# Will this change to a Trainium2 kernel pass its check?

The kernel runs 4 model parts in a row (moonenc, mixerb, ret350, qwenmoe) on the 8 cores of one Trainium2 chip. It is written with Tile and Bass and kept as a source tree under src/, which a build step joins into one file. The check builds it, runs it in the instruction-level simulator with the race detector on, and compares the outputs with a reference. The source before the change passes.

## The change

~~~diff
--- a/src/qwenmoe/attention.py
+++ b/src/qwenmoe/attention.py
@@ -1,44 +1,74 @@
 from src.common import vectors
 from src.common.base import ACT, ALU, AX, BF16, F32
 from src.qwenmoe.config import HEADS, TOKENS
-BLOCKS = ((0, 0), (1, 0), (1, 1))
-def scores(k, h):
-    nc, qT, kT = k.nc, k.buf("qw.qT"), k.buf("qw.kT")
-    rows = slice(64 * h, 64 * (h + 1))
-    ps = k.bank(3 + h, (128, 2, TOKENS), F32)
-    for j in range(2):
-        n, own = 128 * (j + 1), slice(128 * j, 128 * (j + 1))
+TURNS = ((0, 0), (1, 0), (1, 1))
+TILES = [(h, j) for h in range(HEADS) for j in range(2)]
+NAMES = ("scored", "topped", "lit", "inverted", "scaled", "turned", "copied0", "copied1", "mixed", "out")
+class Attention:
+    def __init__(self, k):
+        self.k, self.nc = k, k.nc
+        self.qT, self.kT, self.v, self.top, self.sum, self.p, self.pT, self.mixT = (k.buf("qw." + n) for n in ("qT", "kT", "v", "max", "sum", "p", "pT", "mixT"))
+        self.ident, self.mask = k.buf("ident"), k.buf("qw.mask")
+        self.scores = [k.bank(b, (128, TOKENS), F32) for b in (2, 3, 4, 7)]
+        self.flat, self.out = ([k.bank(b + h, s, d) for h in range(HEADS)] for b, s, d in ((5, (128, 3, 128), BF16), (0, (128, TOKENS), F32)))
+        self.sem = {n: k.signal("qwen_" + n) for n in NAMES}
+    def done(self):
+        lists = {
+            ("scored", 4): [self.qT, self.kT, self.mask],
+            ("topped", 4): self.scores,
+            ("lit", 4): [*self.scores, self.top],
+            ("inverted", 2): [self.sum],
+            ("scaled", 4): [self.p, self.sum],
+            ("turned", 2): [self.p, self.ident],
+            ("copied0", 1): [self.flat[0], self.pT],
+            ("copied1", 1): [self.flat[1], self.pT],
+            ("mixed", 2): [self.v, self.pT],
+            ("out", 2): [*self.out, self.mixT, self.k.buf("columns")],
+        }
+        return {(self.sem[n], count): [t[:] for t in tiles] for (n, count), tiles in lists.items()}
+    def score(self, i, h, j):
+        nc, ps, n, own = self.nc, self.scores[i], 128 * (j + 1), slice(128 * j, 128 * (j + 1))
+        rows = slice(64 * h, 64 * (h + 1))
         for s in range(2):
-            nc.tensor.matmul(ps[:, j, 0:n], lhsT=qT[rows, s, own], rhs=kT[rows, s, 0:n], start=s == 0, stop=False, skip_group_check=True)
-        nc.tensor.matmul(ps[:, j, own], lhsT=k.buf("ident")[:], rhs=k.buf("qw.mask")[:], start=False, stop=True, skip_group_check=True)
-        nc.vector.tensor_reduce(k.buf("qw.max")[:, h, j : j + 1], ps[:, j, 0:n], axis=AX.X, op=ALU.max, negate=True)
-    return ps
-def weights(k, h, ps):
-    nc, p, total = k.nc, k.buf("qw.p"), k.buf("qw.sum")
-    for j in range(2):
-        n = 128 * (j + 1)
-        nc.scalar.activation(p[:, h, j, 0:n], ps[:, j, 0:n], ACT.Exp, bias=k.buf("qw.max")[:, h, j : j + 1], accum_out=total[:, h, j : j + 1])
-    nc.vector.reciprocal(total[:, h, :], total[:, h, :])
-    for j in range(2):
-        n = 128 * (j + 1)
-        nc.vector.tensor_scalar(p[:, h, j, 0:n], p[:, h, j, 0:n], total[:, h, j : j + 1], None, op0=ALU.mult)
-def mixed(k, h):
-    nc, p, pT, v = k.nc, k.buf("qw.p"), k.buf("qw.pT"), k.buf("qw.v")
-    ps = k.bank(5 + h, (128, 3, 128), BF16)
-    for b, (j, i) in enumerate(BLOCKS):
-        nc.tensor.transpose(ps[:, b, :], p[:, h, j, 128 * i : 128 * (i + 1)], k.buf("ident")[:])
-    nc.vector.tensor_copy(pT[:, h], ps[:])
-    out = k.bank(h, (128, TOKENS), F32)
-    cols = slice(128 * h, 128 * (h + 1))
-    nc.tensor.matmul(out[:], lhsT=v[:, 0, cols], rhs=pT[:, h, 0:2].rearrange("p b t -> p (b t)"), start=True, stop=False, skip_group_check=True)
-    nc.tensor.matmul(out[:, 128:], lhsT=v[:, 1, cols], rhs=pT[:, h, 2], start=False, stop=True, skip_group_check=True)
-    nc.scalar.activation(k.buf("qw.mixT")[:, h], out[:], ACT.Identity, bias=vectors.columns(k, "qwenmoe_b_v")[:, h : h + 1])
+            nc.tensor.matmul(ps[:, 0:n], lhsT=self.qT[rows, s, own], rhs=self.kT[rows, s, 0:n], start=s == 0, stop=False, skip_group_check=True)
+        nc.tensor.matmul(ps[:, own], lhsT=self.ident[:], rhs=self.mask[:], start=False, stop=True, skip_group_check=True).then_inc(self.sem["scored"], 1)
+        nc.vector.wait_ge(self.sem["scored"], i + 1)
+        nc.vector.tensor_reduce(self.top[:, h, j : j + 1], ps[:, 0:n], axis=AX.X, op=ALU.max, negate=True).then_inc(self.sem["topped"], 1)
+        nc.scalar.wait_ge(self.sem["topped"], i + 1)
+        nc.scalar.activation(self.p[:, h, j, 0:n], ps[:, 0:n], ACT.Exp, bias=self.top[:, h, j : j + 1], accum_out=self.sum[:, h, j : j + 1]).then_inc(self.sem["lit"], 1)
+    def scale(self, h):
+        nc = self.nc
+        nc.vector.wait_ge(self.sem["lit"], 2 * (h + 1))
+        nc.vector.reciprocal(self.sum[:, h, :], self.sum[:, h, :]).then_inc(self.sem["inverted"], 1)
+        nc.vector.wait_ge(self.sem["inverted"], h + 1)
+        for j in range(2):
+            p = self.p[:, h, j, 0 : 128 * (j + 1)]
+            nc.vector.tensor_scalar(p, p, self.sum[:, h, j : j + 1], None, op0=ALU.mult).then_inc(self.sem["scaled"], 1)
+    def turn(self, h):
+        nc = self.nc
+        nc.tensor.wait_ge(self.sem["scaled"], 2 * (h + 1))
+        for b, (j, i) in enumerate(TURNS):
+            last = nc.tensor.transpose(self.flat[h][:, b, :], self.p[:, h, j, 128 * i : 128 * (i + 1)], self.ident[:])
+        last.then_inc(self.sem["turned"], 1)
+        engine, copy = ((nc.scalar, nc.scalar.copy), (nc.vector, nc.vector.tensor_copy))[h]
+        engine.wait_ge(self.sem["turned"], h + 1)
+        copy(self.pT[:, h], self.flat[h][:]).then_inc(self.sem[f"copied{h}"], 1)
+    def mix(self, h):
+        nc, out, cols = self.nc, self.out[h], slice(128 * h, 128 * (h + 1))
+        nc.tensor.wait_ge(self.sem[f"copied{h}"], 1)
+        nc.tensor.matmul(out[:], lhsT=self.v[:, 0, cols], rhs=self.pT[:, h, 0:2].rearrange("p b t -> p (b t)"), start=True, stop=False, skip_group_check=True)
+        nc.tensor.matmul(out[:, 128:], lhsT=self.v[:, 1, cols], rhs=self.pT[:, h, 2], start=False, stop=True, skip_group_check=True).then_inc(self.sem["mixed"], 1)
+        nc.scalar.wait_ge(self.sem["mixed"], h + 1)
+        bias = vectors.columns(self.k, "qwenmoe_b_v")[:, h : h + 1]
+        nc.scalar.activation(self.mixT[:, h], out[:], ACT.Identity, bias=bias).then_inc(self.sem["out"], 1)
 def emit(k):
-    ps = [scores(k, h) for h in range(HEADS)]
-    for h in range(HEADS):
-        weights(k, h, ps[h])
-    for h in range(HEADS):
-        mixed(k, h)
+    a = Attention(k)
+    with k.tc.tile_critical(name="qwen_attention", done=a.done()):
+        for i, (h, j) in enumerate(TILES):
+            a.score(i, h, j)
+        for step in (a.scale, a.turn, a.mix):
+            for h in range(HEADS):
+                step(h)
     flat = lambda n: k.buf(n)[:].rearrange("p h t -> p (h t)")
     k.exchange.gather(k.buf("qw.mixall")[:].rearrange("p r h t -> p r (h t)"), flat("qw.mixT"), "R p f -> S p R f")
 
--- a/src/ret350/retention.py
+++ b/src/ret350/retention.py
@@ -1,28 +1,39 @@
 from src.common.base import ALU, F32
 from src.common.kernel import LOG_EXP
-from src.common.matmul import accumulate
 from src.ret350.config import BLOCKS, HALF, KSCALE, TOKENS
+ORDER = (2, 3, 0, 1)
+OUT = ((2, ORDER[:2]), (3, ORDER[:2]), (0, ORDER), (1, ORDER))
+NAMES = ("fed", "faded", "mixed", "measured", "copied")
+def halves(t):
+    return t.rearrange("p (m u h) -> p u m h", u=2, h=2)
 def emit(k):
     nc = k.nc
-    qT, kT, v, pT, mix, stats = (k.buf("rt." + n) for n in ("qT", "kT", "v", "pT", "mix", "stats"))
-    parts = lambda t: t.rearrange("p (m u h) -> p u m h", u=2, h=2)
-    for u in (2, 3, 0, 1):
-        ps, fade = k.bank(u, (128, TOKENS), F32), k.buf("rt.fade")[:, u % 2, :]
-        own = slice(u, None, BLOCKS)
-        if u >= 2:
-            accumulate(nc, ps[:], [(kT[:, s, own], qT[:, s, :]) for s in range(2)])
-            nc.vector.scalar_tensor_tensor(pT[:, u, :], ps[:], KSCALE, fade, op0=ALU.mult, op1=ALU.mult)
-        else:
-            half = ps[:, 0 : TOKENS // 2]
-            accumulate(nc, half, [(kT[:, s, own], parts(qT[:, s, :])[:, 0]) for s in range(2)])
-            nc.vector.scalar_tensor_tensor(parts(pT[:, u, :])[:, 0], half.rearrange("p (m h) -> p m h", h=2), KSCALE, parts(fade)[:, 1], op0=ALU.mult, op1=ALU.mult)
+    qT, kT, v, pT, mix, stats, fade = (k.buf("rt." + n) for n in ("qT", "kT", "v", "pT", "mix", "stats", "fade"))
+    scores = {u: k.bank(u, (128, TOKENS), F32) for u in ORDER}
+    out = [k.bank(4 + u, (128, HALF), F32) for u in range(BLOCKS)]
+    fed, faded, mixed, measured, copied = (k.signal("ret_" + n) for n in NAMES)
+    done = {(fed, BLOCKS): [qT, kT], (faded, BLOCKS): [fade, *scores.values()], (mixed, BLOCKS): [pT, v], (measured, BLOCKS): [stats, *out], (copied, BLOCKS): [mix, *out]}
+    with k.tc.tile_critical(name="retention", done={key: [t[:] for t in tiles] for key, tiles in done.items()}):
+        for i, u in enumerate(ORDER):
+            for s in range(2):
+                q = qT[:, s, :] if u >= 2 else halves(qT[:, s, :])[:, 0]
+                ps = scores[u][:] if u >= 2 else scores[u][:, 0 : TOKENS // 2]
+                last = nc.tensor.matmul(ps, lhsT=kT[:, s, u::BLOCKS], rhs=q, start=s == 0, stop=s == 1)
+            last.then_inc(fed, 1)
+            nc.vector.wait_ge(fed, i + 1)
+            table = fade[:, u % 2, :]
+            args = (pT[:, u, :], ps, table) if u >= 2 else (halves(pT[:, u, :])[:, 0], ps.rearrange("p (m h) -> p m h", h=2), halves(table)[:, 1])
+            nc.vector.scalar_tensor_tensor(args[0], args[1], KSCALE, args[2], op0=ALU.mult, op1=ALU.mult).then_inc(faded, 1)
+        for i, (block, seen) in enumerate(OUT):
+            nc.tensor.wait_ge(faded, len(seen))
+            for n, u in enumerate(seen):
+                last = nc.tensor.matmul(out[block][:], lhsT=pT[:, u, block::BLOCKS], rhs=v[:, u, :], start=n == 0, stop=n == len(seen) - 1)
+            last.then_inc(mixed, 1)
+            nc.vector.wait_ge(mixed, i + 1)
+            nc.vector.bn_stats(stats[:, block, :], out[block][:]).then_inc(measured, 1)
+            nc.scalar.wait_ge(measured, i + 1)
+            nc.scalar.copy(mix[:, block, :], out[block][:]).then_inc(copied, 1)
     k.table(LOG_EXP)
-    for b, seen in ((1, (2, 3)), (0, (2, 3, 0, 1))):
-        ps = k.bank(4 + b, (128, 2, HALF), F32)
-        for h in range(2):
-            accumulate(nc, ps[:, h, :], [(pT[:, u, 2 * b + h :: BLOCKS], v[:, u, :]) for u in seen])
-            nc.vector.bn_stats(stats[:, 2 * b + h, :], ps[:, h, :])
-        nc.scalar.copy(mix[:, 2 * b : 2 * b + 2, :], ps[:])
     k.exchange.scatter(k.buf("rt.statsall")[:], stats[:], "R (S a) u c -> S (u a) R c")
     k.exchange.scatter(k.buf("rt.mixall")[:], mix[:], "R (S a) u c -> S (u a) R c")
     k.warm(14, 3)
~~~

## Review

The change replaces Tile-ordered attention and retention code with two tile_critical blocks that carry their own semaphores. Which lines of src/ define or use tile_critical, signal, bank and done?

~~~text
$ grep -rnE 'tile_critical|def signal|\.signal\(|def bank|\.bank\(|done=' src
src/qwenmoe/start.py:6:        ps = k.bank(7, (128, 2, 128), BF16)
src/qwenmoe/attention.py:8:    ps = k.bank(3 + h, (128, 2, TOKENS), F32)
src/qwenmoe/attention.py:27:    ps = k.bank(5 + h, (128, 3, 128), BF16)
src/qwenmoe/attention.py:31:    out = k.bank(h, (128, TOKENS), F32)
src/qwenmoe/out_proj.py:9:        ps = k.bank(2 + u, (128, COLS), F32)
src/qwenmoe/qkv.py:9:        ps = k.bank(j, (128, 2, TOKENS), F32)
src/qwenmoe/qkv.py:22:    ps, cols = k.bank(2, (128, 2, COLS), F32), slice(2 * COLS, 3 * COLS)
src/mixerb/channel_mlp.py:10:    ps = k.bank(4, (128, CC, ROWS), F32)
src/mixerb/channel_norm.py:15:    px = k.bank(6, (128, CC, ROWS), F32)
src/mixerb/channel_norm.py:18:    ps = k.bank(7, (128, KC, ROWS), BF16)
src/mixerb/token_mix.py:11:    ps = k.bank(0, (128, TC, PER_CORE), F32)
src/mixerb/token_mix.py:22:        ps = k.bank(1 + g, (ROWS, 4, PER_CORE), F32)
src/ret350/start.py:6:        ps = k.bank(7 - i, (128, 4, 128), BF16)
src/ret350/mlp.py:17:    ps = k.bank(4, shape, F32)
src/ret350/gate.py:16:        ps = k.bank(4 + h, (128, 4, ROWS), F32)
src/ret350/out_proj.py:6:    ps = k.bank(0, (128, KC, ROWS), F32)
src/ret350/retention.py:10:        ps, fade = k.bank(u, (128, TOKENS), F32), k.buf("rt.fade")[:, u % 2, :]
src/ret350/retention.py:21:        ps = k.bank(4 + b, (128, 2, HALF), F32)
src/ret350/qkvg.py:9:        banks = [k.bank(2 * j + s, (128, TOKENS), F32) for s in range(2)]
src/ret350/qkvg.py:17:        ps = k.bank(4 + u, (128, 2 * HALF), F32)
src/common/arena.py:53:    def bank(self, first, shape, dtype):
src/common/stream.py:48:        with self.tc.tile_critical(name="load_" + names[0].replace(".", "_"), done={(sem, DMA_INC * len(todo)): [self.arena.get(n)[:] for n in names]}) as section:
src/common/mlp.py:19:    banks = [k.bank(BANKS[g], (128, part.stop - part.start, rows), F32) for g, part in enumerate(parts)]
src/common/mlp.py:20:    fed, summed, lit, over = (k.signal("mlp_" + n) for n in ("fed", "summed", "lit", "over"))
src/common/mlp.py:26:    with k.tc.tile_critical(name="mlp", done=done):
src/common/hand_over.py:4:    ps = k.bank(bank, (rows, chunks, 128), BF16)
src/common/vectors.py:27:    ps = k.bank(bank, (128, COUNT), BF16)
src/common/norms.py:22:    ps = k.bank(bank, (128, n), F32)
src/common/kernel.py:13:    def bank(self, first, shape, dtype):
src/common/kernel.py:14:        return self.arena.bank(first, shape, dtype)
src/common/kernel.py:18:        zeros, ps = self.buf("zeros"), self.bank(bank, (128, 512), F32)
src/moonenc/norm.py:9:    ps = k.bank(7, (KP, KC, ROWS), BF16)
src/moonenc/mlp.py:13:    y = k.bank(5, (ROWS, WIDTH), F32)
src/moonenc/attention.py:12:        self.sets = [k.bank(2 * i, (128, 2, 512), F32) for i in range(3)]
src/moonenc/attention.py:13:        self.flat, self.mix = k.bank(6, (128, 128), BF16), k.bank(7, (128, BLOCKS, VPAD), F32)
src/moonenc/attention.py:14:        self.sem = {n: k.signal("attn_" + n) for n in NAMES}
src/moonenc/attention.py:69:    with k.tc.tile_critical(name="attention", done=a.done()):
src/moonenc/out_proj.py:8:    ps = k.bank(7, (KP, KC, ROWS), BF16)
src/moonenc/out_proj.py:12:    y = k.bank(0, (ROWS, WIDTH), F32)
src/moonenc/qkv.py:11:        ps = k.bank(n, (ROWS, WIDTH), F32)
(41 lines in all)
~~~

The grep listed arena.py line 53 as the definition of bank. How are banks and buffers placed?

~~~text
$ cat -n src/common/arena.py | sed -n '1,80p'
1	from dataclasses import dataclass
2	from src.common.base import PSUM, nbytes
3	SBUF_BYTES = 205 * 1024
4	BANK_BYTES = 2048
5	BANKS = 8
6	ALIGN = 64
7	@dataclass(frozen=True)
8	class Buf:
9	    name: str
10	    shape: tuple
11	    dtype: object
12	    first: str
13	    last: str
14	    @property
15	    def size(self):
16	        n = nbytes(self.dtype)
17	        for d in self.shape[1:]:
18	            n *= d
19	        return -(-n // ALIGN) * ALIGN
20	def solve(bufs, stages):
21	    at = {s: i for i, s in enumerate(stages)}
22	    placed, offsets = [], {}
23	    for b in sorted(bufs, key=lambda b: (-b.size, at[b.first])):
24	        assert b.name not in offsets and at[b.first] <= at[b.last], b
25	        taken = sorted((o, o + p.size) for o, p in placed if at[p.first] <= at[b.last] and at[b.first] <= at[p.last])
26	        offset = 0
27	        for low, high in taken:
28	            if offset + b.size <= low:
29	                break
30	            offset = max(offset, high)
31	        placed.append((offset, b))
32	        offsets[b.name] = offset
33	    return offsets, max(o + p.size for o, p in placed)
34	class Arena:
35	    def __init__(self, tc, stack, bufs, stages):
36	        self.bufs = {b.name: b for b in bufs}
37	        self.stages = stages
38	        self.offsets, self.used = solve(bufs, stages)
39	        assert self.used <= SBUF_BYTES, f"the plan needs {self.used} of {SBUF_BYTES} bytes"
40	        self.sbuf = stack.enter_context(tc.tile_pool(name="arena", bufs=1))
41	        self.psum = stack.enter_context(tc.tile_pool(name="banks", bufs=1, space=PSUM))
42	        self.stage = stages[0]
43	        self.live, self.count = {}, 0
44	    def enter(self, stage):
45	        self.stage = stage
46	    def get(self, name):
47	        b, at = self.bufs[name], self.stages.index
48	        assert at(b.first) <= at(self.stage) <= at(b.last), f"{name} used in {self.stage}, planned {b.first}..{b.last}"
49	        if name not in self.live:
50	            tag = name.replace(".", "_")
51	            self.live[name] = self.sbuf.tile(list(b.shape), b.dtype, name=tag, tag=tag, offset=self.offsets[name])
52	        return self.live[name]
53	    def bank(self, first, shape, dtype):
54	        self.count += 1
55	        tag = f"bank{first}_{self.count}"
56	        return self.psum.tile(list(shape), dtype, name=tag, tag=tag, offset=first * BANK_BYTES)
~~~

arena.py lines 53 to 56 give each bank call a new PSUM tile at offset first times 2048. Which pages in docs/ describe tile_critical and its done argument?

~~~text
$ grep -rnE 'tile_critical|critical section|done=' docs
(library or docs, not printed)
~~~

The docs grep pointed to programming-models/02-tile.md lines 118 to 160 for critical sections and done, and says values count from the entry. What exactly does the section wait for at entry, and what does each done key promise about a tile?

~~~text
$ cat -n docs/trainium-docs/programming-models/02-tile.md | sed -n '114,180p'
(library or docs, not printed)
~~~

Lines 137 to 180 of 02-tile.md say that with done= Tile holds a body instruction back until earlier uses of the tensors it touches are over, that counts start from the section's entry, and that the kernel orders the body's instructions against each other. Hazards to settle: banks 2, 7, 0, 1 and 4 to 7 shared with older tiles, PE row-tile order, accum_out completion, SBUF lifetimes, semaphores. Where are the buffers of qw.attn planned, by first and last stage?

~~~text
$ grep -rnE 'Buf\(|\("?(qw|rt)\.|stages|"(ident|columns|zeros)"' src
src/qwenmoe/norm.py:6:    nc, sq, r, mine = k.nc, k.buf("qw.sq"), k.buf("qw.r"), k.buf("qw.hTm")
src/qwenmoe/norm.py:13:    k.exchange.gather(k.buf("qw.hT")[:].rearrange("p r c t -> p r (c t)"), mine[:].rearrange("p c t -> p (c t)"), "R p f -> S p R f")
src/qwenmoe/norm.py:16:    nc, x2 = k.nc, k.buf("qw.x2")
src/qwenmoe/norm.py:19:    k.exchange.scatter(k.buf("qw.xcols")[:], x2[:], "R (u a) (S c) -> S (R a) u c", a=BLOCK)
src/qwenmoe/start.py:10:                nc.tensor.transpose(ps[rows, c, :], k.buf("qw.tables")[:, i, c, :], k.buf("ident")[:])
src/qwenmoe/start.py:12:            nc.scalar.mul(k.buf("qw.turns")[:, j, i, :], ps[:].rearrange("p c t -> p (c t)"), scale)
src/qwenmoe/start.py:14:    out = k.buf("qw.mask")
src/qwenmoe/plan.py:11:        Buf("qw.raw", (128, 2 * KC, 3 * COLS), BF16, LOAD, FOLD),
src/qwenmoe/plan.py:12:        Buf("qw.fold", (128, 2, 3 * COLS), F32, FOLD, FOLD),
src/qwenmoe/plan.py:13:        Buf("qw.w", (128, KC, 3 * COLS), BF16, FOLD, "qw.qkv"),
src/qwenmoe/plan.py:14:        Buf("qw.wo", (128, OC, COLS), BF16, OUT, "qw.out"),
src/qwenmoe/plan.py:15:        Buf("qw.tables", (128, 2, 2, 64), BF16, LOAD, "rt.mlp"),
src/qwenmoe/plan.py:16:        Buf("qw.turns", (128, 2, 2, TOKENS), BF16, "rt.mlp", "qw.qkv"),
src/qwenmoe/plan.py:17:        Buf("qw.mask", (128, 128), BF16, "rt.mlp", "qw.attn"),
src/qwenmoe/plan.py:18:        Buf("qw.sq", (128, KC, ROWS), BF16, "qw.norm", "qw.norm"),
src/qwenmoe/plan.py:19:        Buf("qw.r", (128, ROWS), F32, "qw.norm", "qw.norm"),
src/qwenmoe/plan.py:20:        Buf("qw.hTm", (128, KC, ROWS), BF16, "qw.norm", "qw.qkv"),
src/qwenmoe/plan.py:21:        Buf("qw.hT", (128, CORES, KC, ROWS), BF16, "rt.core", "qw.qkv"),
src/qwenmoe/plan.py:22:        Buf("qw.hV", (128, KC, TOKENS), BF16, "qw.qkv", "qw.qkv"),
src/qwenmoe/plan.py:23:        Buf("qw.x2", (ROWS, WIDTH), BF16, "qw.qkv", "qw.attn"),
src/qwenmoe/plan.py:24:        Buf("qw.xcols", (128, BLOCKS, COLS), BF16, "rt.core", "qw.out"),
src/qwenmoe/plan.py:25:        Buf("qw.work", (128, 4, TOKENS), F32, "qw.qkv", "qw.qkv"),
src/qwenmoe/plan.py:26:        Buf("qw.qT", (128, 2, TOKENS), BF16, "qw.qkv", "qw.attn"),
src/qwenmoe/plan.py:27:        Buf("qw.kT", (128, 2, TOKENS), BF16, "qw.qkv", "qw.attn"),
src/qwenmoe/plan.py:28:        Buf("qw.v", (128, 2, COLS), BF16, "qw.qkv", "qw.attn"),
src/qwenmoe/plan.py:29:        Buf("qw.max", (128, HEADS, 2), F32, "qw.attn", "qw.attn"),
src/qwenmoe/plan.py:30:        Buf("qw.sum", (128, HEADS, 2), F32, "qw.attn", "qw.attn"),
src/qwenmoe/plan.py:31:        Buf("qw.p", (128, HEADS, 2, TOKENS), BF16, "qw.attn", "qw.attn"),
src/qwenmoe/plan.py:32:        Buf("qw.pT", (128, HEADS, 3, 128), BF16, "qw.attn", "qw.attn"),
src/qwenmoe/plan.py:33:        Buf("qw.mixT", (128, HEADS, TOKENS), BF16, "qw.attn", "qw.out"),
src/qwenmoe/plan.py:34:        Buf("qw.mixall", (128, CORES, HEADS, TOKENS), BF16, "rt.core", "qw.out"),
src/qwenmoe/plan.py:35:        Buf("qw.y", (128, BLOCKS, COLS), BF16, "qw.out", "qw.out"),
src/qwenmoe/plan.py:36:        Buf("qw.yall", (128, BLOCKS, CORES * COLS), BF16, "rt.core", "end"),
src/qwenmoe/plan.py:43:    small = [Load("qw.tables", (slice(None), i), rows(g(n))) for i, n in enumerate(("cos", "sin"))]
src/qwenmoe/plan.py:46:        Group(LOAD, [Load("qw.raw", cols(j), rows(g("w_" + n)), 1024) for j, n in enumerate("qkv")]),
src/qwenmoe/plan.py:47:        Group(OUT, [Load("qw.wo", whole, rows(g("w_o")))]),
src/qwenmoe/attention.py:6:    nc, qT, kT = k.nc, k.buf("qw.qT"), k.buf("qw.kT")
src/qwenmoe/attention.py:13:        nc.tensor.matmul(ps[:, j, own], lhsT=k.buf("ident")[:], rhs=k.buf("qw.mask")[:], start=False, stop=True, skip_group_check=True)
src/qwenmoe/attention.py:14:        nc.vector.tensor_reduce(k.buf("qw.max")[:, h, j : j + 1], ps[:, j, 0:n], axis=AX.X, op=ALU.max, negate=True)
src/qwenmoe/attention.py:17:    nc, p, total = k.nc, k.buf("qw.p"), k.buf("qw.sum")
(214 lines in all)
~~~

plan.py lines 29 to 33 begin qw.max, qw.sum, qw.p, qw.pT and qw.mixT in qw.attn, and qw.qT, qw.kT, qw.v and qw.mask end there, so later buffers can take the same bytes. How does Tile order tiles that share bytes through offset= in a pool?

~~~text
$ grep -rnE 'offset=|same bytes|share bytes|overlap(s|ping)? (tile|bytes|slot)' docs/trainium-docs/programming-models/02-tile.md
(library or docs, not printed)
~~~

Line 48 of 02-tile.md says the first write of an offset tile waits for the last use of tiles written earlier on those bytes; the order of stages is a separate matter. How does main.py call the stages?

~~~text
$ grep -rnE '.*' src/main.py
1:from contextlib import ExitStack
2:from src import schedule
3:def input_shard_spec() -> dict[str, tuple]:
4:    return dict(schedule.SHARDS)
5:def tile_stack_moonenc_mixerb_ret350_qwenmoe_kernel(tc, ins: dict, outs: list) -> None:
6:    whole = lambda t: t[(slice(None),) * len(t.shape)]
7:    with ExitStack() as stack:
8:        schedule.run(tc, stack, {name: whole(t) for name, t in ins.items()}, [whole(t) for t in outs])
~~~

main.py hands over to schedule.run. In which order does schedule.py trace the stages?

~~~text
$ grep -rnE '.*' src/schedule.py
1:from src.common import consts, hand_over, rank0, vectors
2:from src.common.arena import Arena, Buf
3:from src.common.base import BF16, CORES, ENGINE
4:from src.common.fold import fold
5:from src.common.kernel import LOG_EXP, Kernel
6:from src.common.stream import Group, Stream
7:from src.mixerb import channel_mlp, channel_norm, norm, plan as mixer_plan, start as mixer_start, token_mix
8:from src.moonenc import attention, mlp, out_proj, plan as moon_plan, qkv, start as moon_start
9:from src.qwenmoe import attention as qwen_attention, norm as qwen_norm, out_proj as qwen_out, plan as qwen_plan, qkv as qwen_qkv, start as qwen_start
10:from src.ret350 import gate, mlp as ret_mlp, norm as ret_norm, out_proj as ret_out, plan as ret_plan, qkvg, retention, start as ret_start
11:STAGES = ["setup", *moon_plan.STAGES, *mixer_plan.STAGES, *ret_plan.STAGES, *qwen_plan.STAGES, "end"]
12:SHARDS = ret_plan.SHARDS | qwen_plan.SHARDS
13:ORDERED = {ENGINE.PE, ENGINE.Activation, ENGINE.DVE, ENGINE.Pool, ENGINE.SP}
14:def all_bufs():
15:    hand = [
16:        Buf("y0", (80, 416), BF16, "mx.norm", "qw.attn"),
17:        Buf("y1T", (128, 6, 80), BF16, "mx.chan", "rt.out"),
18:        Buf("y1", (80, 768), BF16, "rt.qkvg", "qw.attn"),
19:        Buf("y2T", (128, 8, 64), BF16, "rt.mlp", "qw.qkv"),
20:        Buf("y2", (64, 1024), BF16, "qw.qkv", "qw.out"),
21:    ]
22:    shared = consts.bufs("setup", "end") + vectors.bufs("m0.attn", "qw.attn") + hand
23:    return shared + moon_plan.bufs() + mixer_plan.bufs() + ret_plan.bufs() + qwen_plan.bufs()
24:def steps(k, ins, outs):
25:    nc = k.nc
26:    every = [nc.dram_tensor(f"y{i}all", [CORES, rows, n], BF16)[:, :, :] for i, (rows, n) in enumerate(((80, 416), (80, 768), (64, 1024)))]
27:    meet = lambda *names, also=(), more=0: k.exchange.meet([*(k.buf(n)[:] for n in names), *also], len(names) + len(also) + more)
28:    send = lambda i: rank0.send(k, every[i], k.buf(f"y{i}")[:], every[i])
29:    store = lambda i, first, blocks: rank0.store_rows(k, outs[i], every[i], k.buf(f"y{i}")[:], first, blocks)
30:    def setup():
31:        k.table(LOG_EXP)
32:        moon_start.load_rows(k)
33:        consts.make(k)
34:        meet("m0.all", "m0.mix")
35:        moon_start.pads(k)
36:    def late_setup():
37:        mixer_start.load_rows(k)
38:        vectors.make(k, 5)
39:        ret_start.tables(k)
40:        mixer_start.reorder(k)
(88 lines in all)
~~~

The first 40 lines of schedule.py show the setup steps. What are the remaining steps, and what does ORDERED on line 13 impose?

~~~text
$ cat -n src/schedule.py | sed -n '40,88p'
40	        mixer_start.reorder(k)
41	    def ret_fold():
42	        for _ in fold(k, k.buf("rt.w"), k.buf("rt.raw"), vectors.columns(k, "ret350_g_a"), 6, 2, [k.buf("rt.fold")[:]]):
43	            pass
44	    def qwen_fold():
45	        work = [k.buf("qw.fold")[:, i] for i in range(2)]
46	        for _ in fold(k, k.buf("qw.w"), k.buf("qw.raw"), vectors.columns(k, "qwenmoe_g_a"), 8, 8, work):
47	            pass
48	    def ret_mlp_and_fold():
49	        ps = ret_mlp.emit(k)
50	        qwen_start.mask(k)
51	        qwen_fold()
52	        ret_mlp.finish(k, ps)
53	        qwen_start.tables(k)
54	    out = {"setup": [setup]}
55	    for i in range(2):
56	        for s, f in (("qkv", qkv.emit), ("attn", attention.emit), ("out", out_proj.emit), ("mlp", mlp.emit)):
57	            out[f"m{i}.{s}"] = [lambda f=f, i=i: f(k, i)]
58	    out["m0.qkv"] += [lambda: moon_start.tables(k), lambda: ret_start.gaps(k), lambda: consts.make_late(k)]
59	    out["m0.attn"] += [lambda: meet("m1.all", "m1.mix")]
60	    out["m1.qkv"] += [late_setup]
61	    out["m1.attn"] += [lambda: ret_start.fade(k), lambda: meet("mx.hch", "mx.tmall", also=[every[0]])]
62	    out["mx.norm"] = [lambda: norm.emit(k)]
63	    out["mx.tok"] = [lambda: token_mix.emit(k), lambda: send(0), lambda: meet("rt.hT", "rt.sgall", "rt.statsall", "rt.mixall", also=[every[1]])]
64	    out["mx.cnorm"] = [lambda: channel_norm.emit(k)]
65	    out["mx.chan"] = [lambda: channel_mlp.emit(k)]
66	    out["rt.norm"] = [lambda: ret_norm.emit(k), ret_fold]
67	    out["rt.qkvg"] = [lambda: qkvg.emit(k), lambda: hand_over.tokens_first(k, k.buf("y1")[:], k.buf("y1T")[:], 6, nc.scalar.copy)]
68	    out["rt.core"] = [lambda: retention.emit(k), lambda: send(1), lambda: meet("qw.hT", "qw.xcols", "qw.mixall", "qw.yall", also=[every[2]], more=1)]
69	    out["rt.out"] = [lambda: gate.emit(k), lambda: ret_out.emit(k)]
70	    out["rt.mlp"] = [ret_mlp_and_fold]
71	    out["qw.norm"] = [lambda: qwen_norm.emit(k)]
72	    out["qw.qkv"] = [lambda: hand_over.tokens_first(k, k.buf("y2")[:], k.buf("y2T")[:], 3, nc.scalar.copy), lambda: qwen_qkv.emit(k), lambda: qwen_norm.residual(k), lambda: send(2)]
73	    out["qw.attn"] = [lambda: store(0, 0, 5), lambda: store(1, 0, 5), lambda: store(2, 128, 4), lambda: qwen_attention.emit(k)]
74	    out["qw.out"] = [lambda: qwen_out.emit(k), lambda: qwen_out.store(k)]
75	    return out
76	def run(tc, stack, ins, outs):
77	    arena = Arena(tc, stack, all_bufs(), STAGES)
78	    groups = moon_plan.groups(ins) + [Group("m0.attn", vectors.loads(ins))] + mixer_plan.groups(ins) + ret_plan.groups(ins, qwen_plan.groups(ins))
79	    k = Kernel(tc, ins, outs, arena, Stream(tc, arena, groups))
80	    todo = steps(k, ins, outs)
81	    stack.enter_context(tc.manual_schedule(engines=ORDERED))
82	    for stage in STAGES:
83	        arena.enter(stage)
84	        with tc.nc.named_scope(stage):
85	            for step in todo.get(stage, ()):
86	                step()
87	            k.stream.pump(stage)
88	    k.exchange.leave()
~~~

schedule.py line 81 keeps the five engines in traced order, so both sections run at their traced place. Open hazards include whether the increment on an activation with accum_out covers the qw.sum write. Does activation with accum_out give one instruction, so that lit covers qw.sum, and what does transpose return?

~~~text
$ grep -rnE 'def (activation|copy|transpose|bn_stats|tensor_reduce|reciprocal|alloc_semaphore|tensor_scalar)\(|accum_out.*(second|separate|two instr)' lib/concourse
(library or docs, not printed)
~~~

The grep pointed to bass_core_rust.pyi lines 489 and 523 for activation and copy; bass_primitives_rust.pyi gives one BassInstruction for bn_stats, reciprocal and the line 648 transpose. What does activation return, and is accum_out part of the one instruction?

~~~text
$ cat -n lib/concourse/bass_core_rust.pyi | sed -n '484,535p'
(library or docs, not printed)
~~~

The stubs return one BassInstruction for activation with accum_out. Does qwenmoe/qkv.py finish its use of banks 0 to 2 and its writes of qw.qT, qw.kT and qw.v in ordinary code?

~~~text
$ cat -n src/qwenmoe/qkv.py | sed -n '1,40p'
1	from src.common import vectors
2	from src.common.base import CORES, F32
3	from src.common.matmul import accumulate
4	from src.common.rope import turn
5	from src.qwenmoe.config import COLS, HEAD, HEADS, KC, TOKENS
6	def emit(k):
7	    nc, hT, w = k.nc, k.buf("qw.hT"), k.buf("qw.w")
8	    for j, n in ((1, "k"), (0, "q")):
9	        ps = k.bank(j, (128, 2, TOKENS), F32)
10	        for s in range(2):
11	            for c in range(KC):
12	                for h in range(HEADS):
13	                    at = COLS * j + HEAD * h + 64 * s
14	                    done = nc.tensor.matmul(ps[64 * h : 64 * (h + 1), s, :], lhsT=w[:, c, at : at + 64], rhs=hT[:, :, c, :], start=c == 0, stop=c == KC - 1, skip_group_check=True)
15	        if j == 1:
16	            k.stream.gate(done)
17	        tables, bias = k.buf("qw.turns")[:, 1 - j], vectors.columns(k, "qwenmoe_b_" + n)
18	        out, work = k.buf(f"qw.{n}T"), k.buf("qw.work")
19	        turn(nc, (out[:, 0], out[:, 1]), (ps[:, 0], ps[:, 1]), tables[:, 0], tables[:, 1], [work[:, i] for i in range(4)], [bias[:, i : i + 1] for i in range(2)])
20	    hV = k.buf("qw.hV")
21	    nc.scalar.copy(hV[:].rearrange("p c (r t) -> p r c t", r=CORES), hT[:])
22	    ps, cols = k.bank(2, (128, 2, COLS), F32), slice(2 * COLS, 3 * COLS)
23	    for i in range(2):
24	        accumulate(nc, ps[:, i, :], [(hV[:, c, 128 * i : 128 * (i + 1)], w[:, c, cols]) for c in range(KC)])
25	    nc.scalar.copy(k.buf("qw.v")[:], ps[:])
~~~

qkv.py lines 7 to 25 write qw.qT, qw.kT and qw.v, with banks 0 to 2, in ordinary code traced before the section. The hazards of banks, counts, engine order and listed tiles closed on the lines read above; the semaphore limit and the mask matmul's row-group order are weighed as open. Does the changed kernel pass?

## Verdict

1. The change puts retention and qwenmoe attention into tile_critical sections with done lists; before, both were ordinary Tile code without semaphores of their own. By 02-tile.md lines 153 to 169 Tile still holds body instructions back until earlier uses of the tensors they touch are over, and makes dependent later code wait for the values of listed tiles, but inner order is left to the kernel.
2. Inner order, attention: scored, topped, lit, inverted, scaled, turned, copied0, copied1 and mixed are waited on between a producer and its consumer, while out has no wait in the body and stands in the done list; reciprocal to tensor_scalar on one engine is guarded by inverted. The stubs return one BassInstruction for activation with accum_out. Each semaphore is incremented from one engine, and copied is split in two by engine.
3. Inner order, retention: ORDER is (2, 3, 0, 1), so faded 2 covers blocks 2 and 3, and faded 4 covers blocks 0 and 1; the unwritten halves of pT 0 and 1 are not read. bn_stats and copy of a bank are ordered by measured.
4. Values: additions equal the listed 4, 2 and 1; listed tiles end at them.
5. Banks: 2, 3, 4, 7, then 5, 6, then 0, 1; retention 0 to 3 and 4 to 7. None is shared inside a section; 02-tile.md line 48 orders older and later tiles. SBUF: plan.py stages and arena.py line 25 separate the qw buffers.
6. Queues: schedule.py line 81 keeps traced order, and each wait follows its increment there, so no cycle.
7. Open: 64-row matmuls followed by a 128-row mask matmul in one bank; the semaphore supply for 15 names. Both likely harmless.

Forecast: passes.

## The check

~~~text
tile_stack_moonenc_mixerb_ret350_qwenmoe.py: 51 modules, 1417 lines
Relative error of output 0 in the simulator: 4.237e-03
Relative error of output 1 in the simulator: 5.106e-03
Relative error of output 2 in the simulator: 7.607e-03
Relative error of output 3 in the simulator: 8.337e-03
1 passed
~~~

## What the pass rests on

The check printed 1 passed with relative errors up to 8.337e-03, so the answer passes held. The count on scaled in turn() is the one to probe: qw.p is scaled in place and already holds readable values before. Does the race detector report the transposes when that count admits one scaling less?

In src/qwenmoe/attention.py the tensor engine waits in turn() for scaled to reach 2 * (h + 1), so both in-place tensor_scalar writes to qw.p for head h have ended before the transposes read it. With 2 * h + 1 only the j = 0 scaling is covered. The transposes for (1, 0) and (1, 1) then read p[:, h, 1] while the vector engine scales it, with nothing between them. The bytes were already written by the exponentials through the same tile, so the read is not of unwritten memory; a data race on qw_p should be reported.

~~~diff
--- a/src/qwenmoe/attention.py
+++ b/src/qwenmoe/attention.py
@@ -46,7 +46,7 @@
             nc.vector.tensor_scalar(p, p, self.sum[:, h, j : j + 1], None, op0=ALU.mult).then_inc(self.sem["scaled"], 1)
     def turn(self, h):
         nc = self.nc
-        nc.tensor.wait_ge(self.sem["scaled"], 2 * (h + 1))
+        nc.tensor.wait_ge(self.sem["scaled"], 2 * h + 1)
         for b, (j, i) in enumerate(TURNS):
             last = nc.tensor.transpose(self.flat[h][:, b, :], self.p[:, h, j, 128 * i : 128 * (i + 1)], self.ident[:])
         last.then_inc(self.sem["turned"], 1)
~~~

The kernel should build, and the simulator should stop with RaceCondition on qw_p between a vector tensor_scalar write and a tensor-engine transpose read; likely no deadlock and no uninitialized read is reported.

~~~text
tile_stack_moonenc_mixerb_ret350_qwenmoe.py: 51 modules, 1417 lines
E   concourse.bass_interp.WorkerRaceCondition: Worker process crashed during simulation: 1 (exit code 1), 2 (exit code 1), 3 (exit code 1), 4 (exit code 1), 5 (exit code 1), 6 (exit code 1), 7 (exit code 1), 8 (exit code 1)
E   Worker 1 raised bass_rust.RaceCondition: Single-core race (core 0)
E   READ(qw_p_3570) without proper synchronization with prior op WRITE(qw_p_3570) which is DVE instruction #166, but this READ is only synchronized with DVE instructions through #165.
E   Prior Instruction I-3615 : DVE TensorScalarPtr out=[dt.bfloat16@qw_p_3570_set+256:[[1024, 128], [1, 256]]] in=[dt.bfloat16@qw_p_3570_set+256:[[1024, 128], [1, 256]], dt.float32@qw_sum_3569_set+1:[[4, 128], [1, 1]]] op0=AluOpType.mult reverse0=False op1=AluOpType.bypass reverse1=False apply_transpose=False is_tensor_scalar_addr=False is_scalar_tensor_tensor=False is_tensor_tensor_scan=False negate_second_output=False  update:S[qwen_scaled]++1 layer=timed_kernel/qw.attn
E   Current Instruction I-3623 :  PE Matmult out=[dt.bfloat16@bank5_103_3577_set+128:[[384, 128], [1, 128]]] in=[dt.bfloat16@ident_119_set:[[128, 128], [1, 128]], dt.bfloat16@qw_p_3570_set+256:[[1024, 128], [1, 128]]] start_tensor_calc=True stop_tensor_calc=True is_transpose=True tile_size=(128, 128) tile_position=(0, 0)  layer=timed_kernel/qw.attn
E   Prior WRITE AP: PhysicalAccessPattern(ap=[[1024, 128], [1, 256]], offset=256, dtype=dt.bfloat16, dynamic_ap_info=None, memref='qw_p_3570', memsetref='qw_p_3570_set', shape_register=None, bass_ap=None)
E   Current READ AP: PhysicalAccessPattern(ap=[[1024, 128], [1, 128]], offset=256, dtype=dt.bfloat16, dynamic_ap_info=None, memref='qw_p_3570', memsetref='qw_p_3570_set', shape_register=None, bass_ap=None)
E   Shadow view of prior WRITE:2118
E   Shadow view of current READ:990
E   Prior Instruction Traceback:
E     File "test_sim_stack_moonenc_mixerb_ret350_qwenmoe.py", line 1161, in test_tile_stack_moonenc_mixerb_ret350_qwenmoe
E       _rtest()
E     File "test_sim_stack_moonenc_mixerb_ret350_qwenmoe.py", line 867, in test_tile_stack_moonenc_mixerb_ret350_qwenmoe
E       _ret = tile_stack_moonenc_mixerb_ret350_qwenmoe_kernel(tc, ins, outs)
E     File "src/main.py:8, in tile_stack_moonenc_mixerb_ret350_qwenmoe_kernel
E       schedule__run(tc, stack, {name: whole(t) for name, t in ins.items()}, [whole(t) for t in outs])
E     File "src/schedule.py:86, in schedule__run
E       step()
E     File "src/schedule.py:73, in <lambda>
E       out["qw.attn"] = [lambda: store(0, 0, 5), lambda: store(1, 0, 5), lambda: store(2, 128, 4), lambda: qwenmoe_attention__emit(k)]
E     File "src/qwenmoe/attention.py:71, in qwenmoe_attention__emit
E       step(h)
E     File "src/qwenmoe/attention.py:46, in scale
E       nc.vector.tensor_scalar(p, p, self.sum[:, h, j : j + 1], None, op0=common_base__ALU.mult).then_inc(self.sem["scaled"], 1)
E   Current Instruction Traceback:
E     File "test_sim_stack_moonenc_mixerb_ret350_qwenmoe.py", line 1161, in test_tile_stack_moonenc_mixerb_ret350_qwenmoe
E       _rtest()
E     File "test_sim_stack_moonenc_mixerb_ret350_qwenmoe.py", line 867, in test_tile_stack_moonenc_mixerb_ret350_qwenmoe
E       _ret = tile_stack_moonenc_mixerb_ret350_qwenmoe_kernel(tc, ins, outs)
E     File "src/main.py:8, in tile_stack_moonenc_mixerb_ret350_qwenmoe_kernel
E       schedule__run(tc, stack, {name: whole(t) for name, t in ins.items()}, [whole(t) for t in outs])
E     File "src/schedule.py:86, in schedule__run
E       step()
E     File "src/schedule.py:73, in <lambda>
E       out["qw.attn"] = [lambda: store(0, 0, 5), lambda: store(1, 0, 5), lambda: store(2, 128, 4), lambda: qwenmoe_attention__emit(k)]
E     File "src/qwenmoe/attention.py:71, in qwenmoe_attention__emit
E       step(h)
E     File "src/qwenmoe/attention.py:51, in turn
E       last = nc.tensor.transpose(self.flat[h][:, b, :], self.p[:, h, j, 128 * i : 128 * (i + 1)], self.ident[:])
E   caused by RuntimeError: in instruction I-3623: OpDebugInfo(OpDebugInfoData { op_name: None, tensorizer_id: None, filename: Some("tile_stack_moonenc_mixerb_ret350_qwenmoe.py"), lineno: Some(920), bass_funcname: Some("qwenmoe_attention__Attention.turn"), kernel_name: Some("test_tile_stack_moonenc_mixerb_ret350_qwenmoe:timed_kernel/qw.attn"), 
E   (The other workers' errors are in this exception's `raised`, and on stderr.)
1 failed
~~~

## Why

In the changed src/qwenmoe/attention.py, scale() multiplies qw.p in place on the vector engine and increments qwen_scaled twice per head; turn() makes the tensor engine wait for 2 * (h + 1) before it transposes qw.p. The changed kernel passed with that count. With 2 * h + 1, worker 1 (core 0) raised RaceCondition: the transpose read qw_p at offset 256, synchronized with DVE instructions through #165, while the scaling that wrote there was #166. This shows the lower count to be too low for head 0; the runs do not isolate the other waits, the retention section, the done lists or the bank choices.

In these versions, the transposes of qw.p held when each was ordered behind the scaling of what it read, and one raced when the count left that scaling out.

Read before the verdict: src/common/arena.py:1-80, docs/trainium-docs/programming-models/02-tile.md:114-180, src/schedule.py:40-88, lib/concourse/bass_core_rust.pyi:484-535, src/qwenmoe/qkv.py:1-40.
